# Will this change to a Trainium2 kernel pass its check?

The kernel runs 3 model parts in a row (gpt2xl, stablelm, starcoder3) on the 8 cores of one Trainium2 chip. It is written with Tile and Bass and kept as a source tree under src/, which a build step joins into one file. The check builds it, runs it in the instruction-level simulator with the race detector on, and compares the outputs with a reference. The source before the change passes.

## The change

~~~diff
--- a/src/chain.py
+++ b/src/chain.py
@@ -54,8 +54,8 @@
     yield Urgent(False)
     p.w3, p.cache = load3.Weights(k), Cache(k)
     k.stream.issue(*p.w2.down_loads(), after=p.stable.wait)
-    p.cache.load_keys(0)
-    p.cache.load_keys(1)
+    for pair in range(3):
+        p.cache.load_keys(pair)
     k.stream.issue(*p.w3.in_loads())
     p.w2.pad()
     yield from s("gate2", p.mlp2.gate_up())
--- a/src/starcoder3/cache.py
+++ b/src/starcoder3/cache.py
@@ -3,6 +3,7 @@
 from src.common.weave import pe
 from src.starcoder3.config import KV, PAIRS, PAST, TILES
 PER_BANK = 8
+RING = 3
 class Cache:
     def __init__(self, k):
         self.k, self.raw = k, {}
@@ -28,7 +29,7 @@
     def turn_and_load(self, pairs):
         for pair in pairs:
             yield from self.flip(pair)
-            if pair + 2 < PAIRS:
-                self.load_keys(pair + 2)
-            yield 0, 3000
+            if pair + RING < PAIRS:
+                self.load_keys(pair + RING)
+            yield 0, 1500
 
--- a/src/starcoder3/plan.py
+++ b/src/starcoder3/plan.py
@@ -11,7 +11,7 @@
         Item("turn_s", PARTS, BF16, "ln1", "qkv3"),
         *[Item(f"w_in3_{i}", KT // 2 * IN, BF16, "up1", "qkv3") for i in range(2)],
         *[Item(f"w_o3_{i}", HEADS // 2 * QC, BF16, "up1b", "out3") for i in range(2)],
-        Item("k_raw", TILES * PARTS, BF16, "up1", "down1b", bufs=2),
+        Item("k_raw", TILES * PARTS, BF16, "up1", "down1b", bufs=3),
         Item("k_t", PAIRS * (PAST + 4), BF16, "down2", "att3"),
         Item("v3", PAIRS * TILES * PARTS, BF16, "down2", "att3"),
         Item("n3_rows", PREV // 4, BF16, "up1b", "down1b"),
~~~

## Review

The diff raises k_raw from two to three buffers and issues a third key load earlier in src/chain.py. What do the lines of src/starcoder3/cache.py do with the raw tiles, their waits and their release?

~~~text
$ cat -n src/starcoder3/cache.py | sed -n '1,80p'
1	from src.common.stream import Load
2	from src.common.types import BF16, PARTS
3	from src.common.weave import pe
4	from src.starcoder3.config import KV, PAIRS, PAST, TILES
5	PER_BANK = 8
6	class Cache:
7	    def __init__(self, k):
8	        self.k, self.raw = k, {}
9	        self.keys = k.arena.tile("k_t", [PARTS, PAIRS, PAST + 4], BF16)
10	        self.values = k.arena.tile("v3", [PARTS, PAIRS, TILES, PARTS], BF16)
11	    def _source(self, name, pair):
12	        return self.k.ins["starcoder3_" + name][pair // KV, pair % KV].rearrange("(p t) e -> p t e", t=TILES)
13	    def load_keys(self, pair, after=None):
14	        self.raw[pair] = raw = self.k.arena.tile("k_raw", [PARTS, TILES, PARTS], BF16)
15	        self.k.stream.issue(Load([raw], [(raw[:], self._source("k_past", pair))]), after=after)
16	    def value_load(self):
17	        return Load([self.values], [(self.values[:, pair], self._source("v_past", pair)) for pair in range(PAIRS)])
18	    def flip(self, pair):
19	        k, nc, raw = self.k, self.k.nc, self.raw[pair]
20	        for a in range(0, TILES, PER_BANK):
21	            n = min(PER_BANK, TILES - a)
22	            ps = k.arena.flip()
23	            for i in range(n):
24	                nc.tensor.transpose(ps[:, i * PARTS : (i + 1) * PARTS], raw[:, a + i, :], k.consts.ident[:])
25	            copy = nc.vector.tensor_copy if a else nc.scalar.copy
26	            copy(self.keys[:, pair, a * PARTS : (a + n) * PARTS], ps[:, 0 : n * PARTS])
27	            yield pe(PARTS, n), 900
28	    def turn_and_load(self, pairs):
29	        for pair in pairs:
30	            yield from self.flip(pair)
31	            if pair + 2 < PAIRS:
32	                self.load_keys(pair + 2)
33	            yield 0, 3000
~~~

The lines showed load_keys taking a k_raw tile and issuing one Load, flip reading it by transposes, and no explicit release. The lines of src/starcoder3/cache.py name an arena and a stream without showing them. Which files and lines of src/common define Arena, Item and Load?

~~~text
$ grep -rnE 'class |Item\(|^def |import .*(plan|Arena|Stream)' src/common
src/common/sums.py:4:class PartSum:
src/common/arena.py:4:class Item:
src/common/arena.py:10:def meet(a, b):
src/common/arena.py:12:def first_fit(items):
src/common/arena.py:24:def place(items):
src/common/arena.py:34:class Arena:
src/common/groups.py:3:def averager(k, name, n, weight, double=None):
src/common/groups.py:9:def moments(k, out, pieces, name):
src/common/groups.py:16:def combine(k, terms, eps, name):
src/common/groups.py:26:def scale_shift(k, out, x, gain, bias, temp):
src/common/stream.py:2:class Load:
src/common/stream.py:5:class Stream:
src/common/order.py:3:def hold(k, later, earlier, reason):
src/common/weave.py:2:def pe(columns, count=1):
src/common/weave.py:4:class Mark:
src/common/weave.py:7:class Until(Mark):
src/common/weave.py:9:class Urgent:
src/common/weave.py:12:class Lock:
src/common/weave.py:15:def urgent(stage):
src/common/weave.py:19:def run(*stages):
src/common/weave.py:23:def pause(wait):
src/common/weave.py:25:def turn(thread, marks, lock):
src/common/weave.py:51:def interleave(*threads):
src/common/consts.py:2:class Consts:
src/common/vectors.py:3:class Vectors:
src/common/vectors.py:39:class GroupVectors:
src/common/matmul.py:2:def product(k, ps, operands, grain=4):
src/common/matmul.py:8:class ColumnTiles:
src/common/exchange.py:5:class Move:
src/common/exchange.py:13:def gather(out, src, pattern, **sizes):
src/common/exchange.py:15:def scatter(out, src, pattern, **sizes):
src/common/exchange.py:17:class Exchange:
src/common/exchange.py:43:def exchange(k, moves, side=False):
src/common/types.py:15:def size_of(dtype):
src/common/norms.py:4:def rsqrt_steps(k, out, var, eps, name):
src/common/norms.py:19:def rsqrt(k, out, var, eps, name):
src/common/norms.py:21:def normalize(k, out, x, mean, rstd, engine=None):
src/common/norms.py:23:def split(ap, width, piece):
src/common/kernel.py:2:from src.common.arena import Arena
src/common/kernel.py:5:from src.common.stream import Stream
(41 lines in all)
~~~

The grep showed Item, first_fit, place and Arena in src/common/arena.py. Hazards so far: SBUF overflow or overlap from a third k_raw buffer, stream queue blocking, and slot release order. How are item bytes placed and overlaps guarded?

~~~text
$ cat -n src/common/arena.py | sed -n '1,80p'
1	from src.common.types import BANK, BF16, F32, PARTS, size_of
2	from src.phases import INDEX
3	LIMIT = 207 * 1024
4	class Item:
5	    def __init__(self, name, elements, dtype, first, last, bufs=1):
6	        self.name, self.bufs = name, bufs
7	        self.each = (elements * size_of(dtype) + 31) // 32 * 32
8	        self.nbytes = self.each * bufs
9	        self.first, self.last = INDEX[first], INDEX[last]
10	def meet(a, b):
11	    return a.first <= b.last and b.first <= a.last
12	def first_fit(items):
13	    offsets, done, height = {}, [], 0
14	    for it in items:
15	        at = 0
16	        for other in sorted((o for o in done if meet(o, it)), key=lambda o: offsets[o.name]):
17	            if at + it.nbytes <= offsets[other.name]:
18	                break
19	            at = max(at, offsets[other.name] + other.nbytes)
20	        offsets[it.name] = at
21	        height = max(height, at + it.nbytes)
22	        done.append(it)
23	    return height, offsets
24	def place(items):
25	    tries = []
26	    for weight in (0, 1, 2, 4, 8, 16, 64):
27	        order = sorted(items, key=lambda i: (-(i.last - i.first + weight) * i.nbytes, i.name))
28	        tries.append(first_fit(order))
29	        order = sorted(items, key=lambda i: (-(i.last - i.first + 1) // (weight + 1), -i.nbytes, i.name))
30	        tries.append(first_fit(order))
31	    height, offsets = min(tries, key=lambda t: t[0])
32	    assert height <= LIMIT, f"the plan needs {height} bytes a partition"
33	    return offsets
34	class Arena:
35	    def __init__(self, tc, stack, items):
36	        self.items = {i.name: i for i in items}
37	        assert len(self.items) == len(items)
38	        self.offsets = place(items)
39	        self.pool = stack.enter_context(tc.sbuf_pool(name="arena", bufs=1))
40	        self.psum = stack.enter_context(tc.psum_pool(name="psum", bufs=2))
41	    def tile(self, name, shape, dtype):
42	        item, elements = self.items[name], 1
43	        for d in shape[1:]:
44	            elements *= d
45	        used = (elements * size_of(dtype) + 31) // 32 * 32
46	        assert used == item.each or (used < item.each and item.bufs == 1), (name, shape)
47	        return self.pool.tile(list(shape), dtype, name=name, tag=name, bufs=item.bufs, offset=self.offsets[name])
48	    def acc(self):
49	        return self.psum.tile([PARTS, BANK // 4], F32, name="acc", tag="acc", bufs=6)
50	    def flip(self, dtype=BF16):
51	        return self.psum.tile([PARTS, BANK // size_of(dtype)], dtype, name="flip" + str(size_of(dtype)), tag="flip", bufs=2)
~~~

The lines showed offsets fixed by phase lifetimes, first-fit over fourteen orders, and an assert at 207*1024 bytes per partition. Which Items and phase names exist in src, with their sizes?

~~~text
$ grep -rnE 'Item\(' src
src/starcoder3/plan.py:6:        Item("avg3", PARTS, F32, "ln1", "down1b"),
src/starcoder3/plan.py:7:        Item("bias_rows", 2 * QC + 2 * KC, BF16, "ln1", "out3"),
src/starcoder3/plan.py:8:        Item("ones_row", SLOT, BF16, "ln1", "out3"),
src/starcoder3/plan.py:9:        Item("cos_sin", 2, BF16, "ln1", "qkv3"),
src/starcoder3/plan.py:10:        Item("turn_m", PARTS, BF16, "ln1", "qkv3"),
src/starcoder3/plan.py:11:        Item("turn_s", PARTS, BF16, "ln1", "qkv3"),
src/starcoder3/plan.py:12:        *[Item(f"w_in3_{i}", KT // 2 * IN, BF16, "up1", "qkv3") for i in range(2)],
src/starcoder3/plan.py:13:        *[Item(f"w_o3_{i}", HEADS // 2 * QC, BF16, "up1b", "out3") for i in range(2)],
src/starcoder3/plan.py:14:        Item("k_raw", TILES * PARTS, BF16, "up1", "down1b", bufs=2),
src/starcoder3/plan.py:15:        Item("k_t", PAIRS * (PAST + 4), BF16, "down2", "att3"),
src/starcoder3/plan.py:16:        Item("v3", PAIRS * TILES * PARTS, BF16, "down2", "att3"),
src/starcoder3/plan.py:17:        Item("n3_rows", PREV // 4, BF16, "up1b", "down1b"),
src/starcoder3/plan.py:18:        Item("n3_temp", 16 * ODD, F32, "up1b", "down1b"),
src/starcoder3/plan.py:19:        Item("h3_own", KT * ODD, BF16, "up1b", "qkv3"),
src/starcoder3/plan.py:20:        Item("h3_every", CORES * KT * ODD, BF16, "up1b", "qkv3"),
src/starcoder3/plan.py:21:        Item("h3", KT * SLOT, BF16, "up1b", "qkv3"),
src/starcoder3/plan.py:22:        Item("qkv_own", IN_COL, BF16, "down1b", "att3"),
src/starcoder3/plan.py:23:        Item("q_rows", CORES * QC, BF16, "down1b", "att3"),
src/starcoder3/plan.py:24:        Item("k_rows", CORES * KC, BF16, "down1b", "att3"),
src/starcoder3/plan.py:25:        Item("v_new", SEQS * CORES * KC, BF16, "down1b", "att3"),
src/starcoder3/plan.py:26:        Item("q_t", (HEADS + KV) * 4, BF16, "down1b", "att3"),
src/starcoder3/plan.py:27:        Item("q_pad", PAIRS * SLOT, BF16, "ln1", "att3"),
src/starcoder3/plan.py:28:        Item("p3", TILES * PARTS + 4, BF16, "down1b", "att3", bufs=2),
src/starcoder3/plan.py:29:        Item("pt3", (TILES + 1) * PARTS, BF16, "down1b", "att3", bufs=2),
src/starcoder3/plan.py:30:        Item("high3", 3, F32, "down1b", "att3", bufs=2),
src/starcoder3/plan.py:31:        Item("low3", 4, F32, "down1b", "att3", bufs=2),
src/starcoder3/plan.py:32:        Item("sums3", 8, F32, "down1b", "att3", bufs=2),
src/starcoder3/plan.py:33:        Item("mix3", PARTS, BF16, "down1b", "att3", bufs=2),
src/starcoder3/plan.py:34:        Item("mix3_own", HEADS * SEQS, BF16, "down1b", "out3"),
src/starcoder3/plan.py:35:        Item("mix3_every", CORES * HEADS * SEQS, BF16, "down1b", "out3"),
src/starcoder3/plan.py:36:        Item("mix3_t", HEADS * SLOT, BF16, "out3", "out3"),
src/starcoder3/plan.py:37:        Item("x3", OUT_COL, BF16, "ln1", "out3"),
src/starcoder3/plan.py:38:        Item("y2_own", OUT_COL, BF16, "out3", "end"),
src/starcoder3/plan.py:39:        Item("y2", CORES * QC, BF16, "out3", "end"),
src/starcoder3/plan.py:40:    ] + [Item("n3_" + n, s, F32, "up1b", "down1b") for n, s in (("bn", 12), ("m", 2), ("stats", 4), ("stats_newton", 4))]
src/small.py:11:        Item("vec_groups_rows", g.COL, BF16, "ln1", "att1"), Item("vec_groups", 64, F32, "ln1", "up1"),
src/small.py:12:        Item("vec_later_rows", PARTS, BF16, "ln1", "att1"), Item("vec_later", 33, F32, "ln1", "down1b"),
src/small.py:13:        Item("vec_groups3_rows", c.COL, BF16, "ln1", "att1"), Item("vec_groups3", 32, F32, "ln1", "down1b"),
src/gpt2xl/plan.py:6:        Item("ident", PARTS, BF16, "ln1", "end"),
src/gpt2xl/plan.py:7:        Item("mask_qk", PARTS, BF16, "ln1", "att1"),
(106 lines in all)
~~~

The placement uses INDEX from src/phases. In which order do the phases stand there, and where do up1, down1b, down2 and qkv3 fall?

~~~text
$ cat -n src/phases.py | sed -n '1,40p'
1	ORDER = (
2	    "ln1", "qkv0", "qkv1", "proj0", "att1", "up0", "proj1", "down0", "up1", "gate2", "down2", "up1b", "down1a", "down1b",
3	    "qkv3", "att3", "out3", "end",
4	)
5	INDEX = {name: i for i, name in enumerate(ORDER)}
~~~

The item sizes of src/starcoder3/plan.py depend on constants imported from config. What are TILES, PAIRS, PAST, KV and the other sizes in src/starcoder3/config.py?

~~~text
$ cat -n src/starcoder3/config.py | sed -n '1,40p'
1	from src.common.types import ALL, CORES, PARTS
2	B, D, PREV = 24, 3072, 2048
3	PAST = 1408
4	HD, KV, GROUP = 128, 2, 12
5	HEADS = KV * GROUP
6	EPS = 1e-05
7	SCALE = 0.088388348
8	KT = D // PARTS
9	OWN = 24
10	ODD = OWN // 2
11	SEQS = B // CORES
12	PAIRS = SEQS * KV
13	QC = D // CORES
14	KC = KV * HD // CORES
15	TILES = PAST // PARTS
16	SLOT = 32
17	COL = PREV // 4
18	IN = QC + 2 * KC
19	IN_COL = IN // 4
20	OUT_COL = QC // 4
21	BLOCKS = COL // PARTS
22	def k_tile(slot):
23	    return 4 * (slot % 4) + slot // 4 if slot < 16 else slot
24	SHARDS = {
25	    "starcoder3_w_q": (None, ALL),
26	    "starcoder3_b_q": (ALL,),
27	    "starcoder3_w_k": (None, ALL),
28	    "starcoder3_b_k": (ALL,),
29	    "starcoder3_w_v": (None, ALL),
30	    "starcoder3_b_v": (ALL,),
31	    "starcoder3_k_past": (ALL, None, None, None),
32	    "starcoder3_v_past": (ALL, None, None, None),
33	    "starcoder3_w_o": (None, ALL),
34	    "starcoder3_b_o": (ALL,),
35	}
~~~

Which lines of src call turn_and_load, load_keys, value_load and flip, and with which pairs?

~~~text
$ grep -rnE 'turn_and_load|load_keys|value_load|\.flip\(|k_raw|Cache\(' src
src/starcoder3/norm.py:27:        self.flip(rows, small)
src/starcoder3/norm.py:34:        ps = k.arena.flip()
src/starcoder3/plan.py:14:        Item("k_raw", TILES * PARTS, BF16, "up1", "down1b", bufs=2),
src/starcoder3/cache.py:13:    def load_keys(self, pair, after=None):
src/starcoder3/cache.py:14:        self.raw[pair] = raw = self.k.arena.tile("k_raw", [PARTS, TILES, PARTS], BF16)
src/starcoder3/cache.py:16:    def value_load(self):
src/starcoder3/cache.py:22:            ps = k.arena.flip()
src/starcoder3/cache.py:28:    def turn_and_load(self, pairs):
src/starcoder3/cache.py:30:            yield from self.flip(pair)
src/starcoder3/cache.py:32:                self.load_keys(pair + 2)
src/starcoder3/attend.py:35:        ps = k.arena.flip()
src/starcoder3/attend.py:74:        ps = k.arena.flip()
src/starcoder3/qkv.py:40:    ps = k.arena.flip()
src/starcoder3/qkv.py:49:    turned = k.arena.flip(F32)
src/chain.py:36:    p.small.flip()
src/chain.py:55:    p.w3, p.cache = load3.Weights(k), Cache(k)
src/chain.py:57:    p.cache.load_keys(0)
src/chain.py:58:    p.cache.load_keys(1)
src/beside.py:14:    yield from s("keys", p.cache.turn_and_load(range(6)))
src/beside.py:15:    k.stream.issue(p.cache.value_load())
src/common/groups.py:18:    ps = k.arena.flip(F32)
src/common/vectors.py:29:        ps = k.arena.flip()
src/common/vectors.py:52:        ps = k.arena.flip()
src/small.py:54:            part.flip()
src/program.py:38:            small.first.flip()
src/gpt2xl/shared.py:67:        ps = k.arena.flip()
src/gpt2xl/shared.py:95:        ps = k.arena.flip()
src/gpt2xl/project.py:44:        self.flip(rows, vec)
src/gpt2xl/project.py:54:            ps = k.arena.flip()
src/gpt2xl/attend.py:26:        ps = k.arena.flip()
src/gpt2xl/attend.py:75:            ps = k.arena.flip()
src/gpt2xl/ln1.py:69:            ps = k.arena.flip()
src/gpt2xl/ln1.py:83:        ps = k.arena.flip()
src/stablelm/norm.py:32:        self.flip(rows, small)
src/stablelm/norm.py:39:        ps = k.arena.flip()
~~~

The grep gave src/beside.py:14 as the turn_and_load call, over range(6), and line 15 as value_load. The first Item grep was cut at forty lines. Which Items does src/gpt2xl/plan.py declare, with sizes and lifetimes, as candidates to lie under the third k_raw buffer?

~~~text
$ grep -rnE 'Item\(' src/gpt2xl/plan.py
6:        Item("ident", PARTS, BF16, "ln1", "end"),
7:        Item("mask_qk", PARTS, BF16, "ln1", "att1"),
8:        Item("mask_kq", PARTS, BF16, "ln1", "att1"),
9:        Item("vec_first_rows", PARTS, BF16, "ln1", "ln1"),
10:        Item("vec_first", 30, F32, "ln1", "qkv1"),
11:        Item("same32", PARTS, F32, "ln1", "qkv1"),
12:        Item("same64", PARTS, F32, "ln1", "qkv1"),
13:        Item("b_v", OWN_COLS, BF16, "ln1", "qkv1"),
14:        Item("x", D, BF16, "ln1", "ln1", bufs=2),
15:        Item("x_own1", D, BF16, "ln1", "ln1"),
16:        Item("ln1_n", D, BF16, "ln1", "qkv0", bufs=4),
17:        Item("ln1_temp", (KT - 1) * 64, F32, "ln1", "qkv0"),
18:        *[Item("ln1_" + n, w, F32, "ln1", "ln1", bufs=3) for n, w in (("bn", 24), ("mv", 3), ("newton", 4))],
19:        Item("ln1_sums", 2, F32, "ln1", "ln1"),
20:        Item("h1_every", KT * 512, BF16, "ln1", "qkv1"),
21:        Item("h1_own", KT * 64, BF16, "ln1", "qkv1"),
22:        *[Item(n, KT * PARTS, BF16, "ln1", "qkv1") for n in ("w_q", "w_k", "w_qk")],
23:        *[Item(n, KT * OWN_COLS, BF16, "ln1", "qkv1") for n in ("w_v", "w_shared")],
24:        *[Item("own_" + n, w, F32, "ln1", "qkv1") for n, w in (("ranks", 8), ("rank", 1), ("row", 1), ("step", 2))],
25:        Item("shared_v", 6 * HD, BF16, "qkv0", "att1"),
26:        Item("own_stats", 8, F32, "qkv1", "att1"),
27:        Item("own_p", 768, BF16, "qkv1", "att1"),
28:        Item("own_pt", 6 * HD, BF16, "qkv1", "att1"),
29:        Item("wo_pair0", 4 * D, BF16, "ln1", "proj1"),
30:        Item("wo_pair1", 4 * D, BF16, "ln1", "proj1"),
31:        Item("wo_third", CORES // 2 * D, BF16, "ln1", "proj1"),
32:        Item("wo_shared", D, BF16, "ln1", "proj1"),
33:        Item("w_up_tail", UP, BF16, "qkv0", "up1b"),
34:        Item("w_down_last", D, BF16, "qkv0", "down1b"),
35:        Item("v_ones", T // PARTS * OWN_HEADS * (HD + 2), BF16, "ln1", "att1"),
36:        Item("high", 2 * OWN_HEADS, F32, "qkv1", "att1", bufs=3),
37:        Item("low", 32, BF16, "qkv1", "att1", bufs=3),
38:        Item("prob", WIDE, BF16, "qkv1", "att1", bufs=4),
39:        Item("rec", OWN_HEADS, F32, "qkv1", "att1", bufs=4),
40:        Item("mix_rows", OWN_HEADS * HD, BF16, "qkv1", "att1", bufs=4),
41:        Item("ln2_m", 2, F32, "proj0", "down0", bufs=2),
42:        Item("ln2_bn", 12, F32, "proj0", "down0", bufs=2),
43:        Item("ln2", 4, F32, "proj0", "down0", bufs=2),
44:        Item("ln2_newton", 4, F32, "proj0", "down0", bufs=2),
45:        Item("ln2_rows", 2 * COL, BF16, "proj0", "down0"),
(46 lines in all)
~~~

The cut list of src/gpt2xl/plan.py ended at line 45, with at least one match remaining. Which Items does src/stablelm declare, and which phases do they cover?

~~~text
$ grep -rnE 'Item\(|^[A-Z_, ]+ = ' src/stablelm
src/stablelm/config.py:2:T, D, FF = 192, 2048, 5632
src/stablelm/config.py:3:PREV = 1600
src/stablelm/config.py:4:REPEAT = D - PREV
src/stablelm/config.py:5:EPS = 1e-06
src/stablelm/config.py:6:OWN = T // CORES
src/stablelm/config.py:7:SLOT = 32
src/stablelm/config.py:8:HID = FF // CORES
src/stablelm/config.py:9:TILES = HID // PARTS
src/stablelm/config.py:10:HALF = HID - TILES * PARTS
src/stablelm/config.py:11:TURNS = 2
src/stablelm/config.py:12:TURN = OWN // TURNS
src/stablelm/config.py:13:COL = D // 4
src/stablelm/config.py:14:BLOCKS, PREV_COL, TAIL = 3, 400, 16
src/stablelm/config.py:15:MAIN_KT = 15
src/stablelm/config.py:16:SPLIT = REPEAT - PREV_COL
src/stablelm/config.py:17:SHARDS = {
src/stablelm/plan.py:6:        Item("avg2_a", PARTS, F32, "ln1", "up1"),
src/stablelm/plan.py:7:        Item("avg2_b", PARTS, F32, "ln1", "up1"),
src/stablelm/plan.py:8:        Item("x2", COL, BF16, "ln1", "down1b"),
src/stablelm/plan.py:9:        Item("n2_rows", PREV_COL, BF16, "up1", "up1"),
src/stablelm/plan.py:10:        Item("n2_temp", 12 * OWN, F32, "up1", "up1"),
src/stablelm/plan.py:11:        Item("h2s_own", MAIN_KT * OWN, BF16, "up1", "gate2"),
src/stablelm/plan.py:12:        Item("h2s_tail", 4 * OWN, BF16, "up1", "gate2"),
src/stablelm/plan.py:13:        Item("h2s_dup16", OWN, BF16, "up1", "gate2"),
src/stablelm/plan.py:14:        Item("h2s_dup48", OWN, BF16, "up1", "gate2"),
src/stablelm/plan.py:15:        Item("h2s", CORES * MAIN_KT * OWN, BF16, "up1", "gate2"),
src/stablelm/plan.py:16:        Item("h2s_mixed", CORES * OWN, BF16, "up1", "gate2"),
src/stablelm/plan.py:17:        Item("w_in2_dup", 3 * 2 * HID, BF16, "up0", "gate2"),
src/stablelm/plan.py:18:        Item("w_in2_mixed", 2 * HID, BF16, "up0", "gate2"),
src/stablelm/plan.py:19:        Item("tanh2", T, F32, "gate2", "gate2", bufs=2),
src/stablelm/plan.py:20:        Item("silu2", T, F32, "gate2", "gate2", bufs=2),
src/stablelm/plan.py:21:        Item("hidden2", (TILES + 1) * TURNS * PARTS, BF16, "up1", "down2"),
src/stablelm/plan.py:22:        Item("part2", TURNS * D, BF16, "down2", "down1b"),
src/stablelm/plan.py:23:        Item("parts2", CORES * COL, BF16, "down2", "down1b"),
src/stablelm/plan.py:24:        Item("y1", COL, BF16, "down2", "qkv3"),
src/stablelm/plan.py:26:    out += [Item(f"w_in2_{b}", 4 * 2 * HID, BF16, "att1", "gate2") for b in range(3)]
src/stablelm/plan.py:27:    out += [Item(f"w_down2_{i}", 3 * D, BF16, "up0", "down2") for i in range(2)]
src/stablelm/plan.py:28:    return out + [Item("n2_" + n, s, F32, "up1", "up1") for n, s in (("bn", 12), ("a", 2), ("b", 2), ("stats", 4), ("stats_newton", 4))]
~~~

The Item grep in src/gpt2xl/plan.py stopped at line 45. Which Items follow there?

~~~text
$ cat -n src/gpt2xl/plan.py | sed -n '40,75p'
40	        Item("mix_rows", OWN_HEADS * HD, BF16, "qkv1", "att1", bufs=4),
41	        Item("ln2_m", 2, F32, "proj0", "down0", bufs=2),
42	        Item("ln2_bn", 12, F32, "proj0", "down0", bufs=2),
43	        Item("ln2", 4, F32, "proj0", "down0", bufs=2),
44	        Item("ln2_newton", 4, F32, "proj0", "down0", bufs=2),
45	        Item("ln2_rows", 2 * COL, BF16, "proj0", "down0"),
46	        Item("ln2_temp", MAIN_KT * 32, F32, "proj0", "down0"),
47	        Item("ln2_tail_temp", PARTS, F32, "proj0", "down0"),
48	    ]
49	    out += [Item(f"w_up{b}", 4 * UP, BF16, "qkv0", "up1b") for b in range(3)]
50	    out += [Item(f"w_down{i}", 2 * D, BF16, "qkv0", "down1b") for i in range(3)]
51	    return out + [Item(f"{n}{h}", T, BF16, "ln1", "att1") for n in "qk" for h in range(OWN_HEADS)]
52	LIVES = (("qkv1", "proj0", "att1", "up0", "down0", "up1"), ("att1", "proj1", "down0", "up1", "down1b", "out3"))
53	def of_chunk(c, att, proj, norm, up, down, end):
54	    n = c.n
55	    last_up = "up1b" if c.index else up
56	    x1_from, h2_from = ("up0", "up0") if c.index else (proj, norm)
57	    rows = [
58	        ("avg", PARTS, F32, "ln1", norm), ("xg_own", c.width, BF16, "ln1", proj), ("x1", c.width, F32, x1_from, end),
59	        ("hT", KT * c.tokens, BF16, "ln1", "qkv0" if c.index == 0 else "qkv1"),
60	        ("send_pair", CORES * n, BF16, att, proj), ("send_third", CORES * n, BF16, att, proj),
61	        ("mix_pair", CORES * n, BF16, att, proj), ("mix_third", (CORES + 1) * n, BF16, att, proj),
62	        ("mix_shared", n, BF16, "ln1", proj), ("mask_own", c.tokens, BF16, "ln1", "att1"), ("own_keys", c.tokens, F32, "ln1", "ln1"),
63	        ("own_query", 1, F32, "ln1", "ln1"), ("own_kv", n, BF16, "qkv0", "att1"), ("own_q", n, BF16, "qkv0", "att1"),
64	        ("all_kv", CORES * n, BF16, "qkv0", "att1"), ("own_h", KT * n, BF16, "ln1", "qkv1"), ("h2_own", MAIN_KT * n, BF16, h2_from, up),
65	        ("h2_own_tail", 4 * n, BF16, h2_from, up), ("h2", CORES * MAIN_KT * n, BF16, h2_from, last_up),
66	        ("h2_tail", CORES * n, BF16, "ln1", last_up), ("hidden", len(UP_TILES) * c.tokens, BF16, up, down),
67	        ("part", c.turns * D, BF16, "up1b" if c.index else down, end), ("y0", c.width, BF16, "up1b" if c.index else down, end),
68	        ("parts", CORES * c.width, BF16, "up1b" if c.index else down, end),
69	    ]
70	    return [Item(c.name(name), *rest) for name, *rest in rows]
71	def items():
72	    return shared() + [item for c, lives in zip(CHUNKS, LIVES) for item in of_chunk(c, *lives)]
~~~

Those lines gave the Items. The third buffer adds 11*128*2=2816 bytes. Sizes of gpt2xl and shared Items use constants. Which token ranges, tile widths and names do CHUNKS give?

~~~text
$ cat -n src/gpt2xl/config.py | sed -n '1,45p'
1	from src.common.types import ALL, CORES, PARTS
2	T, D, FF = 768, 1600, 6400
3	HEADS, HD = 25, 64
4	EPS = 1e-05
5	SCALE = 0.125
6	KT = 13
7	LAST = D - (KT - 1) * PARTS
8	OWN_HEADS = 3
9	OWN_COLS = OWN_HEADS * HD
10	SHARED = CORES * OWN_COLS
11	UP = FF // CORES
12	UP_TILES = [PARTS] * (UP // PARTS) + [UP % PARTS]
13	COL = 400
14	BLOCKS = 3
15	TAIL = COL - BLOCKS * PARTS
16	MAIN_KT = 4 * BLOCKS
17	SHARDS = {
18	    "gpt2xl_w_up": (None, ALL),
19	    "gpt2xl_b_up": (ALL,),
20	    "gpt2xl_w_down": (ALL, None),
21	}
22	class Chunk:
23	    def __init__(self, index, start, end, ranges):
24	        self.index, self.start, self.end, self.ranges = index, start, end, ranges
25	        self.tokens = end - start
26	        self.n = self.tokens // CORES
27	        self.tiles = range(start // PARTS, end // PARTS)
28	        self.groups = PARTS // self.n
29	        self.width = D // self.groups
30	        self.pieces = self.width // COL
31	        self.turns = self.n * CORES // PARTS
32	    def name(self, text):
33	        return f"{text}{self.index}"
34	CHUNKS = (
35	    Chunk(0, 0, 256, ((0, 0, 24), (24, 192, 8))),
36	    Chunk(1, 256, 768, ((0, 256, 64),)),
37	)
~~~

The config lines gave chunks of 256 and 512 tokens. Separately, how does src/common/weave.py use the yielded 1500 and the marks?

~~~text
$ cat -n src/common/weave.py | sed -n '1,75p'
1	CLOCK = 1.95
2	def pe(columns, count=1):
3	    return count * max(columns / CLOCK, 30)
4	class Mark:
5	    def __init__(self, name):
6	        self.name = name
7	class Until(Mark):
8	    pass
9	class Urgent:
10	    def __init__(self, flag):
11	        self.flag = flag
12	class Lock:
13	    def __init__(self, flag):
14	        self.flag = flag
15	def urgent(stage):
16	    yield Urgent(True)
17	    yield from stage
18	    yield Urgent(False)
19	def run(*stages):
20	    for stage in stages:
21	        for _ in stage:
22	            pass
23	def pause(wait):
24	    yield 0, wait
25	def turn(thread, marks, lock):
26	    while True:
27	        if thread["wants"]:
28	            if lock and lock[0] is not thread:
29	                return None
30	            lock[:] = [thread]
31	            thread["wants"] = False
32	        step = next(thread["stage"], None)
33	        if step is None:
34	            thread["done"] = True
35	            return None
36	        if isinstance(step, Until):
37	            if step.name not in marks:
38	                thread["until"] = step.name
39	                return None
40	        elif isinstance(step, Mark):
41	            marks.add(step.name)
42	        elif isinstance(step, Urgent):
43	            thread["urgent"] = step.flag
44	        elif isinstance(step, Lock):
45	            thread["wants"] = step.flag
46	            if not step.flag:
47	                assert lock[0] is thread
48	                lock.clear()
49	        else:
50	            return step
51	def interleave(*threads):
52	    now, marks, lock = 0, set(), []
53	    state = [dict(stage=t, ready=0, until=None, urgent=False, done=False, wants=False) for t in threads]
54	    while state:
55	        free = [s for s in state if (s["until"] is None or s["until"] in marks) and not (s["wants"] and lock)]
56	        assert free, [s["until"] for s in state]
57	        ready = [s for s in free if s["ready"] <= now]
58	        if not ready:
59	            now = min(s["ready"] for s in free)
60	            continue
61	        pick = next((s for s in ready if s["urgent"]), ready[0])
62	        pick["until"] = None
63	        step = turn(pick, marks, lock)
64	        if pick["done"]:
65	            state.remove(pick)
66	        elif step:
67	            now += step[0]
68	            pick["ready"] = now + step[1]
69	    return now
~~~

src/common/weave.py:68 only uses 1500 for readiness. Does the check pass?

## Verdict

1. The change gives k_raw a third buffer (11*128*2=2816 bytes), issues pair 2 in src/chain.py before in_loads, loads pair+3 after the flip of each pair with pair+3 below PAIRS (pairs 0 to 2), and shortens a yield to 1500.
2. Reuse: pair+3 needs a k_raw buffer again, and its load is emitted after the transposes of flip(pair) (cache.py:24).
3. Queue: pair 2 has a fresh slot and needs no flip; later loads wait for work emitted earlier. A cycle is unlikely, although the scheduler's final order was not read.
4. Interleaving: the yield moves only readiness (weave.py:68).
5. Memory weighs most. The up1b items sum to about 207328 bytes against 207*1024=211968 (arena.py:3,32). The area order with weight 4 comes out above the limit. The size order (weight 64) puts w_in2 at 0-33792, k_raw at 125440-133888, hidden1 at 70208-77376 and w_up up to 188672. place takes the smallest try, so the assert likely holds. Small items were summed, not each placed, so this stays likely rather than proved.

Forecast: passes.

## The check

~~~text
tile_stack_gpt2xl_stablelm_starcoder3.py: 47 modules, 2123 lines
Relative error of output 0 in the simulator: 3.961e-03
Relative error of output 1 in the simulator: 5.584e-03
Relative error of output 2 in the simulator: 6.183e-03
1 passed
~~~

## What the pass rests on

The changed kernel passed, which shows the placement fitted but not which buffer choice is vital. With the change, src/chain.py loads pair 2 before flip(0) is emitted. What does the Tile page say on a slot whose holder is read after the next tile took it?

~~~text
$ grep -rnE '[Dd]eadlock|[Rr]elease[ds]?.*slot|slot.*release' docs/trainium-docs/programming-models/02-tile.md
(library or docs, not printed)
~~~

The grep pointed to docs/trainium-docs/programming-models/02-tile.md:206, on slots freed only by a later instruction of the same engine. Do the lines around it say whether written order binds each engine, so that a slot freed on another engine can still be waited for?

~~~text
$ cat -n docs/trainium-docs/programming-models/02-tile.md | sed -n '190,214p'
(library or docs, not printed)
~~~

In cache.py flip(0) reads its raw tile on the tensor engine and the load stands on the sync queue. Which lines of src issue work on nc.sync, so that a load blocked there could hold something that flip(0) needs?

~~~text
$ grep -rnE 'nc\.sync|queue or|side else|side=|manual_schedule' src
src/starcoder3/out.py:9:        k, queue = self.k, self.k.nc.sync
src/starcoder3/out.py:29:        self.exchange = Exchange(k, moves, side=True)
src/chain.py:22:    swap = p.swap[0].exchange(side=False, more=p.shared.moves())
src/chain.py:64:    finish.write(k.nc.sync)
src/filler.py:31:    wait = p.swap[1].exchange(side=True).open().send()
src/tail.py:23:    p.finish2.write(k.nc.sync)
src/tail.py:51:    finish.write(k.nc.sync, 0)
src/tail.py:53:    finish.write(k.nc.sync, 1)
src/common/sums.py:5:    def __init__(self, k, name, groups, turns, width, side=False):
src/common/stream.py:18:                    (queue or self.k.nc.sync).dma_start(dst, src).then_inc(sem, 16)
src/common/exchange.py:18:    def __init__(self, k, moves, side=False, behind=()):
src/common/exchange.py:24:        self.block = self.k.tc.collective(replica_groups=GROUPS, shared_outs=outs, sems=len(self.groups), stream="side" if self.side else None)
src/common/exchange.py:43:def exchange(k, moves, side=False):
src/common/kernel.py:13:        self.stack.enter_context(self.tc.manual_schedule())
src/gpt2xl/finish.py:8:        self.sum = PartSum(k, chunk.name("parts"), chunk.groups, chunk.turns, chunk.width, side=chunk.index == 1)
src/gpt2xl/ln1.py:91:        self.wait = exchange(k, [gather(self.every[:].rearrange("p r k n -> p r (k n)"), self.own[:].rearrange("p k n -> p (k n)"), "R p f -> S p R f")], side=True)
src/stablelm/finish.py:19:            k.nc.sync.dma_start(self.x[at, 0:width], rows[:, a : a + width])
src/stablelm/finish.py:21:                k.nc.sync.dma_start(self.x[at, width:COL], rows[:, 0 : COL - width])
~~~

The src grep showed manual_schedule, without engines=, in src/common/kernel.py:13. By the Tile page (02-tile.md), inside such a region every engine keeps to the order in which its instructions were written. The grep also showed loads going to nc.sync by default (src/common/stream.py:18), among them the one that fills the raw tile of flip(0). Fewer buffers may merely stall. The k_raw count meets a provable byte limit instead. Does the assert at src/common/arena.py:32 refuse five buffers?

The buffer count of three keeps the plan under 207*1024=211968 bytes a partition. At up1b the live Items sum to about 207328 bytes, and k_raw from up1 to down1b is among them. Two further buffers of 11*128*2=2816 bytes each raise that sum to 207328+2*2816=212960, above the limit in each placement order. No line of the loads changes. The assert in src/common/arena.py:32 should stop the build before a simulation starts.

~~~diff
--- a/src/starcoder3/plan.py
+++ b/src/starcoder3/plan.py
@@ -11,7 +11,7 @@
         Item("turn_s", PARTS, BF16, "ln1", "qkv3"),
         *[Item(f"w_in3_{i}", KT // 2 * IN, BF16, "up1", "qkv3") for i in range(2)],
         *[Item(f"w_o3_{i}", HEADS // 2 * QC, BF16, "up1b", "out3") for i in range(2)],
-        Item("k_raw", TILES * PARTS, BF16, "up1", "down1b", bufs=3),
+        Item("k_raw", TILES * PARTS, BF16, "up1", "down1b", bufs=5),
         Item("k_t", PAIRS * (PAST + 4), BF16, "down2", "att3"),
         Item("v3", PAIRS * TILES * PARTS, BF16, "down2", "att3"),
         Item("n3_rows", PREV // 4, BF16, "up1b", "down1b"),
~~~

Out of memory is likely, saying that the plan needs at least 212960 bytes a partition, against a limit of 211968; no core should run.

~~~text
tile_stack_gpt2xl_stablelm_starcoder3.py: 47 modules, 2123 lines
src/main.py:13: in tile_stack_gpt2xl_stablelm_starcoder3_kernel
src/common/kernel.py:12: in __enter__
src/common/arena.py:38: in __init__
src/common/arena.py:32: in common_arena__place
E   AssertionError: the plan needs 213888 bytes a partition
1 failed
~~~

## Why

In src/starcoder3/plan.py the change raises k_raw from two to three buffers, each 11*128*2=2816 bytes a partition. place in src/common/arena.py keeps the lowest of its placements, and its assert at line 32 allows 207*1024=211968 bytes. The changed kernel passed, so its plan met that limit. With bufs=5 and the rest of the changed kernel as it was, the build stopped at that assert with 213888 bytes. These runs bear out the byte limit alone. In src/starcoder3/cache.py, turn_and_load emits the load of pair+RING, where that is below PAIRS, after flip(pair), whose transposes read a raw tile; no run isolates that order or the sync queue. With the other Items unchanged, the plans with two and three k_raw buffers kept within the limit and passed, while the plan with five exceeded it and was refused.

Read before the verdict: src/starcoder3/cache.py:1-80, src/common/arena.py:1-80, src/phases.py:1-40, src/starcoder3/config.py:1-40, src/gpt2xl/plan.py:40-75, src/gpt2xl/config.py:1-45, src/common/weave.py:1-75.
